# Will this change to a Trainium2 kernel pass its check?

The kernel runs 3 model parts in a row (ditl, mixerb, mamba370) on the 8 cores of one Trainium2 chip. It is written with Tile and Bass and kept as a source tree under src/, which a build step joins into one file. The check builds it, runs it in the instruction-level simulator with the race detector on, and compares the outputs with a reference. The source before the change passes.

## The change

~~~diff
--- a/src/ditl/oproj.py
+++ b/src/ditl/oproj.py
@@ -22,8 +22,8 @@
     v.tensor_tensor(getattr(t, f"xb{half}")[:], f32(k, bank, 256), t.mrows[:, GATE1_BIAS, :], ALU.add).then_inc(k.DVE, 1)
     c.dve += 1
     c.bank[bank] = (k.DVE, c.dve)
-def emit(k, c, half, bt, bo):
-    t, p, v, p0, a0, d0 = k.t, k.pe, k.dve, c.pe, c.act, c.dve
+def emit(k, c, half, bt, bo, between=None):
+    t, p, v, p0, a0 = k.t, k.pe, k.dve, c.pe, c.act
     g = lambda n: getattr(t, n + str(half))
     p.wait_ge(*c.bank[bt])
     for i in range(2):
@@ -33,6 +33,11 @@
         p.transpose(bf16(k, bt)[:, i * 128:i * 128 + 128], g("mixR")[:, i, :], t.id[:]).then_inc(k.PE, 1)
         k.act.wait_ge(k.PE, p0 + 1 + i)
         k.act.copy(g("mixT")[:, :, 16 * i:16 * i + 16], bf16(k, bt)[:, i * 128:i * 128 + 128].rearrange("p (r a) -> p r a", a=16)).then_inc(k.ACT, 1)
+    c.pe, c.act = p0 + 2, a0 + 2
+    c.bank[bt] = (k.ACT, a0 + 2)
+    if between:
+        between(k, c)
+    d0 = c.dve
     wait(k, p, cfg.L_WO)
     p.wait_ge(k.ACT, a0 + 2)
     p.wait_ge(*c.bank[bo])
@@ -40,11 +45,12 @@
         for q in range(4):
             mm = p.matmul(k.banks[32 * q:32 * q + 32, bo, :256], lhsT=g("mixT")[:, r, :], rhs=t.wo[:, r, q * 256:q * 256 + 256], start=r == 0, stop=r == 7)
     mm.then_inc(k.PE, 1)
-    v.wait_ge(k.PE, p0 + 3)
+    c.pe += 1
+    v.wait_ge(k.PE, c.pe)
     v.tensor_tensor(g("x1")[:], f32(k, bo, 256), t.mrows[:, GATE1, :], ALU.mult).then_inc(k.DVE, 1)
     v.wait_ge(k.DVE, d0 + 1)
     v.scalar_tensor_tensor(g("x1")[:], g("x1")[:], 1.0, g("xb")[:], ALU.mult, ALU.add, accum_out=g("nss")[:, 0:1]).then_inc(k.DVE, 1)
-    c.pe, c.act, c.dve = p0 + 3, a0 + 2, d0 + 2
+    c.dve = d0 + 2
     ownernorm.squares(k, c, g("x1")[:], g("nss"), g("nsq")[:])
-    c.bank[bt], c.bank[bo] = (k.ACT, a0 + 2), (k.DVE, d0 + 1)
+    c.bank[bo] = (k.DVE, d0 + 1)
 
--- a/src/main.py
+++ b/src/main.py
@@ -13,11 +13,11 @@
     spec |= {"mamba370_w_z": cols, "mamba370_dt_bias": vec, "mamba370_a_log": vec, "mamba370_skip": vec,
              "mamba370_w_dt": cols, "mamba370_g_o": vec, "mamba370_w_o": rows}
     return spec
-def store(nc, dst, full):
+def store(nc, dst, full, last=None):
     dst = dst.rearrange("(i p) (q c) -> p q i c", p=128, c=256)
     src = full[:].rearrange("p (q i) c -> p q i c", i=2)
-    for i in range(2):
-        nc.sync.dma_start(out=dst[:, :, i, :], in_=src[:, :, i, :])
+    for i, queue in enumerate((nc.sync, last or nc.sync)):
+        queue.dma_start(out=dst[:, :, i, :], in_=src[:, :, i, :])
 def tile_stack_ditl_mixerb_mamba370_kernel(tc, ins, outs):
     nc = tc.nc
     with arena.open_arena(nc, schedule.REGIONS) as (t, banks):
@@ -29,5 +29,5 @@
         store(nc, outs[0][256:512, :], t.y0f1)
         store(nc, outs[0][0:256, :], t.y0f0)
         store(nc, outs[1], t.y1f)
-        store(nc, outs[2], t.y2f)
+        store(nc, outs[2], t.y2f, nc.scalar)
 
--- a/src/schedule.py
+++ b/src/schedule.py
@@ -105,22 +105,24 @@
     own = c.pe
     mod.gathered(k, c)
     qkv.queries(k, c)
-    mod.along_rows(k, c, mod.GATE1, 2)
-    rows1 = (k.ACT, c.act)
-    oproj.prepare(k, c, 1, 3, own, rows1)
-    mod.along_rows(k, c, mod.SCALE2, 5)
-    oproj.emit(k, c, 1, 5, 3)
-    warm.spin(k, c, 2, 1)
+    warm.spin(k, c, 3, 1)
+    def first_gate(k, c):
+        mod.along_rows(k, c, mod.GATE1, 2)
+        c.rows1 = (k.ACT, c.act)
+        oproj.prepare(k, c, 1, 3, own, c.rows1)
+    oproj.emit(k, c, 1, 5, 4, first_gate)
+    mod.along_rows(k, c, mod.SCALE2, 6)
+    warm.spin(k, c, 1, 1)
     norm2.statistics(k, c, 1, 2)
     norm2.emit(k, c, 1, 2, 5)
     attention.prepare(k, c, 0)
     oproj.own_rows(k, c, 0, 5)
-    oproj.prepare(k, c, 0, 5, c.pe, rows1)
+    oproj.prepare(k, c, 0, 5, c.pe, c.rows1)
     mod.along_rows(k, c, mod.GATE2, 6)
     c.rows2 = (k.ACT, c.act)
     finish.prepare(k, c, 1)
     attention.transposes(k, c)
-    warm.spin(k, c, 6, 5)
+    warm.spin(k, c, 3, 5)
     mlp.up(k, c, 1, (2, 3))
     hid = c.hid
     attention.results(k, c, 0)
@@ -203,6 +205,8 @@
     conv.silu(k, c, t.sT[:, put, :], 0, conv.BANK[put])
     conv.silu(k, c, t.sT[:, get, :], 1, conv.BANK[get])
     ready = c.dve
+    gate.tanh(k, c, 0)
+    gate.silu(k, c, 0)
     decay.fades(k, c, 0, 5)
     decay.spread(k, c, 6)
     conv.taps(k, c, v0)
@@ -223,10 +227,8 @@
     decay.fades(k, c, 1, 6)
     link.link(k, c, 0)
     link.values(k, c, 2)
-    gate.tanh(k, c, 0)
     gate.tanh(k, c, 1)
     link.link(k, c, 1)
-    gate.silu(k, c, 0)
     gate.silu(k, c, 1)
     mix.mix(k, c, 0, 3)
     mix.mix(k, c, 1, 4)
~~~

## Review

The change moves oproj's gate rows between the transposes and the matmul, moves gate.tanh and gate.silu of half 0 earlier, and sends the second half of one output store on another queue. What do lines 1 to 80 of src/schedule.py show of the order of calls?

~~~text
$ cat -n src/schedule.py | sed -n '1,80p'
1	from src.common import exchange, setup, stream, warm
2	from src.common.arena import end_of
3	from src.common.exchange import ARRIVED, LEFT
4	from src.common.kit import ALU, start_counts
5	from src.ditl import attention, config as dcfg, finish, mlp, modulation as mod, norm1, norm2, oproj, plan as dplan, qkv
6	from src.mamba370 import config as bcfg, conv, decay, fold as bfold, gate, link, mix, out as bout, plan as bplan, rms
7	from src.mixerb import channel_mlp, channel_norm, config as mcfg, fold as mfold, plan as mplan, token_mix, token_norm
8	RA = (0, dplan.MODULATION)
9	RL = (0, bplan.LATE)
10	RT = (6144, mplan.ROWS)
11	RO = (end_of(RA), dplan.OUT)
12	RF = (RO[0], bplan.FADES)
13	R0 = (end_of(RO), setup.REGION + dplan.WEIGHTS + dplan.SMALL)
14	R1 = (end_of(R0), dplan.EARLY)
15	RM = (end_of(R0), mplan.ACTS)
16	R2 = (max(end_of(R1), end_of(RM)), dplan.of_half(1) + dplan.of_half(0))
17	R3 = (end_of(R2), dplan.RESULT + mplan.WEIGHTS + bplan.WEIGHTS)
18	RB = (R2[0], bplan.ACTS)
19	REGIONS = [RA, RL, RT, RO, RF, R0, R1, RM, R2, R3, RB]
20	ARRIVALS = ["first", "modA", "modB", "mix1a", "mix1b", "mix0a", "mix0b", "h21", "h20", "rs1a", "rs1b", "rs0a", "rs0b", "y01", "y00",
21	            "th0", "th1", "c0a", "c0b", "c1a", "c1b", "xn0", "xn1", "xT", "ba", "bb", "y2"]
22	GATES = ["modA", "mix1b", "h21"]
23	def all_loads(k, pid):
24	    block0, block1 = mcfg.loads(k)
25	    return dcfg.loads(k, pid) + block0 + block1[:2] + bcfg.loads(k, pid) + block1[2:]
26	def emit(k):
27	    c = start_counts(k)
28	    c.wcu, c.turned1 = [0, 0], [0] * 4
29	    t = k.t
30	    static = all_loads(k, 0)
31	    k.at = stream.table([len(b) for b in static])
32	    stream.issue(k, k.act, static, 0, dcfg.ON_ACT)
33	    stream.issue(k, k.sp, static, dcfg.ON_ACT, dcfg.L_WMA)
34	    pid = k.sp.partition_id()
35	    bundles = all_loads(k, pid)
36	    def load(first, last, behind):
37	        k.sp.wait_ge(getattr(k.L, behind), LEFT)
38	        stream.issue(k, k.sp, bundles, first, last)
39	    stream.issue(k, k.sp, bundles, dcfg.L_WMA, dcfg.L_WV)
40	    ditl_front(k, c)
41	    k.sp.wait_ge(k.DVE, c.ident)
42	    load(dcfg.L_WV, dcfg.L_WUP, "modA")
43	    load(dcfg.L_WUP, dcfg.END, "mix1b")
44	    ditl_back(k, c)
45	    k.sp.wait_ge(k.PE, c.mod_read)
46	    load(mcfg.FIRST, mcfg.SECOND, "h21")
47	    x = mixer(k, c)
48	    k.sp.wait_ge(k.X.th0, ARRIVED)
49	    stream.issue(k, k.sp, bundles, mcfg.SECOND, len(bundles))
50	    mamba(k, c, x)
51	    e = k.pool
52	    for n in ("first", "y01", "y00", "xn1", "y2"):
53	        e.wait_ge(getattr(k.X, n), ARRIVED)
54	    e.wait_ge(k.sent, c.sent)
55	    e.wait_ge(k.DVE, c.dve)
56	    e.wait_ge(k.ACT, c.act)
57	    e.wait_ge(k.PE, c.pe)
58	    e.nop().then_inc(k.end, 1)
59	    stored = {"y0f1": "y01", "y0f0": "y00", "y1f": "xn1", "y2f": "y2"}
60	    done = {(getattr(k.X, x), ARRIVED): [getattr(t, n)[:]] for n, x in stored.items()}
61	    done[(k.end, 1)] = [getattr(t, n)[:] for n in vars(t) if n not in stored] + [k.banks[:]]
62	    return done
63	def ditl_front(k, c):
64	    t = k.t
65	    setup.first(k, c)
66	    exchange.gather_slots(k, c, t.heard[:2], t.mhalf[:2], "first")
67	    setup.rest(k, c)
68	    mod.silu_cond(k, c)
69	    norm1.stats_on_act(k, c, 0)
70	    norm1.stats(k, c, 1)
71	    g = c.pool
72	    norm1.stats(k, c, 2)
73	    norm1.scale(k, c, 0, g - 1, k.act, ALU.add)
74	    norm1.scale(k, c, 1, g, k.act)
75	    norm1.stats(k, c, 3)
76	    mod.product(k, c, t.wmA, 2, dcfg.L_WMA, 4)
77	    at = c.pe
78	    mod.columns(k, c, dcfg.L_WMA, t.vrowA2[:], t.vcolA[:, 8:10], 5)
79	    k.dve.wait_ge(k.DVE, c.dve)
80	    mod.send(k, c, t.mineA, t.mA, t.vcolA[:, dcfg.BMA:dcfg.BMA + 2], 4, at, "modA")
~~~

The lines gave the region list and the start of the front half, but not the changed order itself. What do lines 81 to 160 show of the back half, around oproj.prepare, oproj.emit and warm.spin?

~~~text
$ cat -n src/schedule.py | sed -n '81,160p'
81	    warm.spin(k, c, 2, 7)
82	    norm1.scale(k, c, 2, g + 1, None)
83	    norm1.scale(k, c, 3, g + 2, k.act)
84	    norm1.copy_on_dve(k, c, 2)
85	    mod.columns(k, c, dcfg.L_VB, t.vrowB[:], t.vcolB[:, 0:22], 5)
86	    c.vcolB = c.dve
87	    warm.spin(k, c, 2, 7)
88	    norm1.modulate(k, c)
89	    qkv.keys_and_queries(k, c)
90	    qkv.values(k, c, (0,))
91	    attention.scores(k, c, 1)
92	    qkv.values(k, c, (1, 2, 3))
93	    attention.weigh(k, c, 1, second_modulation, qkv.copy_values)
94	def second_modulation(k, c):
95	    t = k.t
96	    mod.product(k, c, t.wmB, 4, dcfg.L_WMB, 0)
97	    c.mod_read = c.pe
98	    mod.columns(k, c, dcfg.L_WMB, t.vrowB2[:], t.vcolB[:, 22:26], 1)
99	    k.dve.wait_ge(k.DVE, c.dve)
100	    mod.send(k, c, t.mineB, t.mB, t.vcolB[:, dcfg.BMB:dcfg.BMB + 4], 0, c.mod_read, "modB")
101	def ditl_back(k, c):
102	    bfold.constants(k, c)
103	    warm.spin(k, c, 2, 5)
104	    oproj.own_rows(k, c, 1, 3)
105	    own = c.pe
106	    mod.gathered(k, c)
107	    qkv.queries(k, c)
108	    mod.along_rows(k, c, mod.GATE1, 2)
109	    rows1 = (k.ACT, c.act)
110	    oproj.prepare(k, c, 1, 3, own, rows1)
111	    mod.along_rows(k, c, mod.SCALE2, 5)
112	    oproj.emit(k, c, 1, 5, 3)
113	    warm.spin(k, c, 2, 1)
114	    norm2.statistics(k, c, 1, 2)
115	    norm2.emit(k, c, 1, 2, 5)
116	    attention.prepare(k, c, 0)
117	    oproj.own_rows(k, c, 0, 5)
118	    oproj.prepare(k, c, 0, 5, c.pe, rows1)
119	    mod.along_rows(k, c, mod.GATE2, 6)
120	    c.rows2 = (k.ACT, c.act)
121	    finish.prepare(k, c, 1)
122	    attention.transposes(k, c)
123	    warm.spin(k, c, 6, 5)
124	    mlp.up(k, c, 1, (2, 3))
125	    hid = c.hid
126	    attention.results(k, c, 0)
127	    mlp.down(k, c, 1, 0, hid, (0, 1))
128	    mlp.down(k, c, 1, 1, hid, (4, 5))
129	    mfold.columns(k, c, 6)
130	    mfold.token_rows(k, c, 0, 2)
131	    oproj.emit(k, c, 0, 7, 6)
132	    finish.emit(k, c, 1, 1)
133	    finish.send(k, c, 1)
134	def mixer(k, c):
135	    t = k.t
136	    x, sums, full, arrival = t.y01[:96, :], t.yss1[:96, :], t.y0f1, k.X.y01
137	    for b in mcfg.BLOCKS:
138	        half0 = c.squared
139	        token_norm.emit(k, c, b, x, sums, 3)
140	        if b == 0:
141	            c.squared = half0
142	            norm2.statistics(k, c, 0, 2)
143	            norm2.emit(k, c, 0, 2, 7)
144	            finish.prepare(k, c, 0)
145	            mfold.bias(k, c, 0, 5)
146	            mfold.gain(k, c, 0)
147	            warm.spin(k, c, 3, 0)
148	        else:
149	            mlp.down(k, c, 0, 0, c.hid0, (2, 3))
150	            mfold.bias(k, c, 1, 5)
151	            mfold.gain(k, c, 1)
152	            bfold.vectors(k, c, 4)
153	            bfold.diagonals(k, c)
154	            bfold.weights(k, c)
155	        token_mix.emit(k, c, b, full, arrival)
156	        warm.spin(k, c, 7, 2)
157	        channel_norm.emit(k, c, b)
158	        warm.spin(k, c, 2, 2)
159	        channel_mlp.emit(k, c, b)
160	        if b == 0:
~~~

The schedule names oproj.prepare and oproj.emit among the changed calls. How does src/ditl/oproj.py prepare its rows, and which banks, counts and waits does emit use before the change?

~~~text
$ cat -n src/ditl/oproj.py | sed -n '1,55p'
1	from src.common import exchange, ownernorm
2	from src.common.kit import ALU, bf16, f32
3	from src.common.stream import wait
4	from src.ditl import config as cfg
5	from src.ditl.modulation import GATE1, GATE1_BIAS
6	def own_rows(k, c, half, bank):
7	    t, p = k.t, k.pe
8	    wait(k, p, cfg.L_PICK)
9	    p.wait_ge(k.DVE, c.blank)
10	    p.wait_ge(*c.bank[bank])
11	    for n in cfg.L_X:
12	        wait(k, p, n)
13	    for i in range(2):
14	        for q in range(4):
15	            mm = p.matmul(k.banks[32 * q:32 * q + 32, bank, :256], lhsT=t.pick[:, 16 - 16 * i:48 - 16 * i], rhs=t.x[:, 2 * half + i, q * 256:q * 256 + 256], start=i == 0, stop=i == 1)
16	    mm.then_inc(k.PE, 1)
17	    c.pe += 1
18	def prepare(k, c, half, bank, at, rows):
19	    t, v = k.t, k.dve
20	    v.wait_ge(k.PE, at)
21	    v.wait_ge(*rows)
22	    v.tensor_tensor(getattr(t, f"xb{half}")[:], f32(k, bank, 256), t.mrows[:, GATE1_BIAS, :], ALU.add).then_inc(k.DVE, 1)
23	    c.dve += 1
24	    c.bank[bank] = (k.DVE, c.dve)
25	def emit(k, c, half, bt, bo):
26	    t, p, v, p0, a0, d0 = k.t, k.pe, k.dve, c.pe, c.act, c.dve
27	    g = lambda n: getattr(t, n + str(half))
28	    p.wait_ge(*c.bank[bt])
29	    for i in range(2):
30	        p.wait_ge(getattr(k.X, f"mix{half}{'ab'[i]}"), exchange.ARRIVED)
31	        if i == 1:
32	            p.wait_ge(k.ACT, a0 + 1)
33	        p.transpose(bf16(k, bt)[:, i * 128:i * 128 + 128], g("mixR")[:, i, :], t.id[:]).then_inc(k.PE, 1)
34	        k.act.wait_ge(k.PE, p0 + 1 + i)
35	        k.act.copy(g("mixT")[:, :, 16 * i:16 * i + 16], bf16(k, bt)[:, i * 128:i * 128 + 128].rearrange("p (r a) -> p r a", a=16)).then_inc(k.ACT, 1)
36	    wait(k, p, cfg.L_WO)
37	    p.wait_ge(k.ACT, a0 + 2)
38	    p.wait_ge(*c.bank[bo])
39	    for r in range(8):
40	        for q in range(4):
41	            mm = p.matmul(k.banks[32 * q:32 * q + 32, bo, :256], lhsT=g("mixT")[:, r, :], rhs=t.wo[:, r, q * 256:q * 256 + 256], start=r == 0, stop=r == 7)
42	    mm.then_inc(k.PE, 1)
43	    v.wait_ge(k.PE, p0 + 3)
44	    v.tensor_tensor(g("x1")[:], f32(k, bo, 256), t.mrows[:, GATE1, :], ALU.mult).then_inc(k.DVE, 1)
45	    v.wait_ge(k.DVE, d0 + 1)
46	    v.scalar_tensor_tensor(g("x1")[:], g("x1")[:], 1.0, g("xb")[:], ALU.mult, ALU.add, accum_out=g("nss")[:, 0:1]).then_inc(k.DVE, 1)
47	    c.pe, c.act, c.dve = p0 + 3, a0 + 2, d0 + 2
48	    ownernorm.squares(k, c, g("x1")[:], g("nss"), g("nsq")[:])
49	    c.bank[bt], c.bank[bo] = (k.ACT, a0 + 2), (k.DVE, d0 + 1)
~~~

oproj.py lines 36 to 49 wait on c.bank[bo], and the changed emit moves the bookkeeping of bank bt before the gate rows. Does modulation.along_rows wait on the banks it takes, and which counts and tiles does it touch?

~~~text
$ cat -n src/ditl/modulation.py | sed -n '1,80p'
1	from src.common import exchange
2	from src.common.kit import ACT, ALU, bf16, f32
3	from src.common.stream import wait
4	from src.ditl import config as cfg
5	def silu_cond(k, c):
6	    t, p0, a0, d0 = k.t, c.pe, c.act, c.dve
7	    wait(k, k.pe, cfg.L_COND)
8	    k.pe.wait_ge(k.DVE, c.ident)
9	    k.pe.transpose(bf16(k, 5, 8), t.vrowA[:], t.id[:8, :8]).then_inc(k.PE, 1)
10	    k.dve.wait_ge(k.PE, p0 + 1)
11	    k.dve.tensor_copy(t.vcolA[:, 0:8], bf16(k, 5, 8)).then_inc(k.DVE, 1)
12	    cond = t.vcolA[:, cfg.COND:cfg.COND + 8]
13	    k.act.wait_ge(k.DVE, d0 + 1)
14	    k.act.activation(t.sg[:], cond, ACT.Tanh, scale=0.5).then_inc(k.ACT, 1)
15	    k.dve.wait_ge(k.ACT, a0 + 1)
16	    k.dve.tensor_scalar(t.sg[:], t.sg[:], 0.5, 0.5, ALU.mult, ALU.add).then_inc(k.DVE, 1)
17	    k.dve.wait_ge(k.DVE, d0 + 2)
18	    k.dve.tensor_tensor(t.sc[:], t.sg[:], cond, ALU.mult).then_inc(k.DVE, 1)
19	    c.pe, c.act, c.dve = p0 + 1, a0 + 1, d0 + 3
20	    c.sc = d0 + 3
21	    c.bank[5] = (k.DVE, d0 + 1)
22	def columns(k, c, load, src, dst, bank):
23	    n = src.shape[0]
24	    wait(k, k.pe, load)
25	    k.pe.wait_ge(*c.bank[bank])
26	    k.pe.transpose(bf16(k, bank, n), src, k.t.id[:n, :n]).then_inc(k.PE, 1)
27	    k.dve.wait_ge(k.PE, c.pe + 1)
28	    k.dve.tensor_copy(dst, bf16(k, bank, n)).then_inc(k.DVE, 1)
29	    c.pe, c.dve = c.pe + 1, c.dve + 1
30	    c.bank[bank] = (k.DVE, c.dve)
31	def product(k, c, w, n, load, bank):
32	    wait(k, k.pe, load)
33	    k.pe.wait_ge(k.DVE, c.sc)
34	    k.pe.wait_ge(*c.bank[bank])
35	    for m in range(n):
36	        for kk in range(8):
37	            mm = k.pe.matmul(f32(k, bank)[:, m:m + 1], lhsT=w[:, kk, m * 128:m * 128 + 128], rhs=k.t.sc[:, kk:kk + 1], start=kk == 0, stop=kk == 7)
38	    mm.then_inc(k.PE, 1)
39	    c.pe += 1
40	def send(k, c, mine, every, bias, bank, at, name):
41	    n = mine.shape[1]
42	    k.dve.wait_ge(k.PE, at)
43	    k.dve.tensor_tensor(mine[:], f32(k, bank, n), bias, ALU.add).then_inc(k.DVE, 1)
44	    c.dve += 1
45	    c.bank[bank] = (k.DVE, c.dve)
46	    k.pool.wait_ge(k.DVE, c.dve)
47	    exchange.gather_slots(k, c, every[:], mine[:], name)
48	GATE1, GATE1_BIAS, SCALE2, SHIFT2, GATE2, GATE2_BIAS = range(6)
49	def gathered(k, c):
50	    t, v, d0 = k.t, k.dve, c.dve
51	    mB = t.mB[:].rearrange("p r n -> p (r n)")
52	    at = lambda j: mB[:, j:j + 8]
53	    v.wait_ge(k.X.modB, exchange.ARRIVED)
54	    v.wait_ge(k.DVE, c.vcolB)
55	    v.tensor_copy(t.mcols[:, GATE1, :], at(cfg.GATE1)).then_inc(k.DVE, 1)
56	    v.tensor_tensor(t.mcols[:, GATE1_BIAS, :], at(cfg.GATE1), t.vcolB[:, cfg.BO:cfg.BO + 8], ALU.mult).then_inc(k.DVE, 1)
57	    v.tensor_scalar(t.mcols[:, SCALE2, :], at(cfg.SCALE2), 1.0, None, ALU.add).then_inc(k.DVE, 1)
58	    v.tensor_copy(t.mcols[:, SHIFT2, :], at(cfg.SHIFT2)).then_inc(k.DVE, 1)
59	    v.tensor_copy(t.mcols[:, GATE2, :], at(cfg.GATE2)).then_inc(k.DVE, 1)
60	    v.tensor_tensor(t.mcols[:, GATE2_BIAS, :], at(cfg.GATE2), t.vcolB[:, cfg.BDN:cfg.BDN + 8], ALU.mult).then_inc(k.DVE, 1)
61	    v.wait_ge(k.DVE, d0 + 6)
62	    v.tensor_copy(t.mhl[:, 0], t.mcols[:]).then_inc(k.DVE, 1)
63	    v.wait_ge(k.DVE, d0 + 7)
64	    v.tensor_tensor(t.mhl[:, 1], t.mcols[:], t.mhl[:, 0], ALU.subtract).then_inc(k.DVE, 1)
65	    c.dve = c.mcols = d0 + 8
66	def along_rows(k, c, first, bank):
67	    t = k.t
68	    k.pe.wait_ge(k.DVE, c.mcols)
69	    k.pe.wait_ge(*c.bank[bank])
70	    for n in range(2):
71	        for f in range(2):
72	            at = n * 256 + f * 128
73	            for term in range(2):
74	                for q in range(4):
75	                    col = t.mhl[:, term, first + n, 2 * q + f:2 * q + f + 1]
76	                    mm = k.pe.matmul(k.banks[32 * q:32 * q + 32, bank, at:at + 128], lhsT=col.to_broadcast([128, 32]), rhs=t.id[:], start=term == 0, stop=term == 1)
77	    mm.then_inc(k.PE, 1)
78	    c.pe += 1
79	    k.act.wait_ge(k.PE, c.pe)
80	    k.act.copy(t.mrows[:, first:first + 2, :].rearrange("p n c -> p (n c)"), f32(k, bank)).then_inc(k.ACT, 1)
~~~

oproj.emit line 48 calls squares from src/common, and along_rows advances counters that emit captured earlier. What does src/common/ownernorm.py do with the ACT, DVE and c.squared counts?

~~~text
$ cat -n src/common/ownernorm.py | sed -n '1,60p'
1	from src.common.kit import ACT, ALU, f32
2	def squares(k, c, x, sums, scratch):
3	    k.act.wait_ge(k.DVE, c.dve)
4	    k.act.activation(scratch, x, ACT.Square, accum_out=sums[:, 1:2]).then_inc(k.ACT, 1)
5	    k.pool.wait_ge(k.DVE, c.dve)
6	    k.pool.tensor_scalar(sums[:, 2:3], sums[:, 0:1], -1.0, None, ALU.mult).then_inc(k.POOL, 1)
7	    c.act, c.pool = c.act + 1, c.pool + 1
8	    c.squared = (c.act, c.pool)
9	def stats(k, c, sums, var, rs, fold, bank):
10	    n, p = sums.shape[0], k.pe
11	    ps = f32(k, bank, 3, n)
12	    p.wait_ge(*c.bank[bank])
13	    p.matmul(ps, lhsT=k.t.epsr[:, 0:n], rhs=k.t.epsr[:, 128:131], start=True, stop=False)
14	    p.wait_ge(k.ACT, c.squared[0])
15	    p.wait_ge(k.POOL, c.squared[1])
16	    p.matmul(ps, lhsT=fold, rhs=sums, start=False, stop=True).then_inc(k.PE, 1)
17	    k.dve.wait_ge(k.PE, c.pe + 1)
18	    k.dve.tensor_scalar(var, ps[:, 2:3], ps[:, 0:1], ps[:, 1:2], ALU.mult, ALU.add).then_inc(k.DVE, 1)
19	    k.pool.wait_ge(k.DVE, c.dve + 1)
20	    k.pool.tensor_tensor(rs, var, k.t.mhalf[:n, 0:1], ALU.pow).then_inc(k.POOL, 1)
21	    c.dve, c.pe, c.pool = c.dve + 1, c.pe + 1, c.pool + 1
22	    c.rs[bank] = c.pool
23	def scaled(k, c, x, rs, gain, shift, mid, out, bank):
24	    v, d0, n = k.dve, c.dve, x.shape[0]
25	    v.scalar_tensor_tensor(mid, x, f32(k, bank, 1, n), gain, ALU.subtract, ALU.mult).then_inc(k.DVE, 1)
26	    v.wait_ge(k.DVE, d0 + 1)
27	    v.wait_ge(k.POOL, c.rs[bank])
28	    v.scalar_tensor_tensor(out, mid, rs, shift, ALU.mult, ALU.add).then_inc(k.DVE, 1)
29	    c.dve = d0 + 2
30	    c.bank[bank] = (k.DVE, d0 + 1)
~~~

The changed schedule moves along_rows of SCALE2 behind emit with bank 6, and norm2 takes bank 5 and the SCALE2 rows. What does src/ditl/norm2.py wait for before it reads mrows?

~~~text
$ cat -n src/ditl/norm2.py | sed -n '1,60p'
1	from src.common import exchange, ownernorm
2	from src.common.kit import bf16
3	from src.ditl.modulation import SCALE2, SHIFT2
4	def statistics(k, c, half, bs):
5	    g = lambda n: getattr(k.t, n + str(half))
6	    ownernorm.stats(k, c, g("nss")[:], g("nvar")[:], g("nrs")[:], k.t.blk4[:].rearrange("p q b -> p (q b)"), bs)
7	def emit(k, c, half, bs, bt):
8	    t, p = k.t, k.pe
9	    g = lambda n: getattr(t, n + str(half))
10	    ownernorm.scaled(k, c, g("x1")[:], g("nrs")[:], t.mrows[:, SCALE2, :], t.mrows[:, SHIFT2, :], g("h2c")[:], g("h2n")[:], bs)
11	    p.wait_ge(k.DVE, c.dve)
12	    p.wait_ge(*c.bank[bt])
13	    for f in range(2):
14	        mm = p.transpose(bf16(k, bt)[:, f * 128:f * 128 + 128], g("h2n")[:, f * 128:f * 128 + 128], t.id[:])
15	    mm.then_inc(k.PE, 1)
16	    c.pe += 1
17	    k.act.wait_ge(k.PE, c.pe)
18	    k.act.copy(g("h2T")[:].rearrange("p (q f) s -> p f q s", f=2), bf16(k, bt, 256).rearrange("p (f q s) -> p f q s", f=2, q=4)).then_inc(k.ACT, 1)
19	    c.act += 1
20	    c.bank[bt] = (k.ACT, c.act)
21	    k.pool.wait_ge(k.ACT, c.act)
22	    exchange.gather_slots(k, c, g("h2")[:], g("h2T")[:].rearrange("p j s -> p (j s)"), f"h2{half}")
~~~

The number of warm.spin rounds changes from 2 and 6 to 3, 1 and 3, and banks move. What does src/common/warm.py write to its bank, and does it wait on or update c.bank?

~~~text
$ cat -n src/common/warm.py | sed -n '1,40p'
1	from src.common.kit import f32
2	def spin(k, c, n, bank):
3	    k.pe.wait_ge(*c.bank[bank])
4	    k.pe.wait_ge(k.DVE, c.ident)
5	    for _ in range(n):
6	        k.pe.matmul(f32(k, bank), lhsT=k.t.id[:], rhs=k.t.ones[:].unsqueeze(1).to_broadcast([128, 4, 128]), start=True, stop=True)
~~~

The changed calls in ditl_back take banks 1, 2, 3, 4, 5 and 6, and warm.spin(k, c, 2, 5), schedule.py line 103, writes bank 5 before them. Which banks and counts does weigh in src/ditl/attention.py set?

~~~text
$ cat -n src/ditl/attention.py | sed -n '1,80p'
1	from src.common import exchange
2	from src.common.kit import ACT, ALU, AX, bf16, f32
3	T_AT, A_AT = (1, 2, 6, 8), (5, 7, 9, 10)
4	M_AT, C_AT, X_AT = (1, 2, 3, 4), (5, 6, 11, 12), (10, 14)
5	T_BANK = (4, 7)
6	def scores(k, c, half):
7	    t, p = k.t, k.pe
8	    p.wait_ge(k.ACT, c.kT)
9	    p.wait_ge(k.DVE, c.qT)
10	    for u in range(4):
11	        i, hs = u // 2, slice(u % 2 * 64, u % 2 * 64 + 64)
12	        q0 = half * 256 + i * 128
13	        p.wait_ge(*c.bank[u])
14	        p.matmul(f32(k, u), lhsT=t.qT[hs, q0:q0 + 128], rhs=t.kT[hs, :], start=True, stop=True).then_inc(k.PE, 1)
15	    c.pe += 4
16	    c.scores = c.pe - 3
17	def weigh(k, c, half, between, behind):
18	    t, p, v, p0, a0, d0 = k.t, k.pe, k.dve, c.pe, c.act, c.dve
19	    g = lambda n: getattr(t, n + str(half))
20	    mx, sm, rc, mix, pr, pT = *(g(n) for n in ("mx", "sm", "rc", "mix")), t.pr, t.pT
21	    def maximum(u):
22	        v.wait_ge(k.PE, c.scores + u)
23	        v.tensor_reduce(mx[:, u:u + 1], f32(k, u), AX.X, ALU.max, negate=True).then_inc(k.DVE, 1)
24	    def exponential(u):
25	        k.act.wait_ge(k.DVE, d0 + M_AT[u])
26	        k.act.activation(pr[:, u, :], f32(k, u), ACT.Exp, bias=mx[:, u:u + 1], accum_out=sm[:, u:u + 1]).then_inc(k.ACT, 1)
27	    def transposed(u):
28	        p.wait_ge(k.ACT, a0 + 1 + u)
29	        p.wait_ge(*(c.bank[T_BANK[u]] if u < 2 else (k.DVE, d0 + C_AT[u - 2])))
30	        for kt in range(4):
31	            mm = p.transpose(bf16(k, T_BANK[u % 2])[:, kt * 128:kt * 128 + 128], pr[:, u, kt * 128:kt * 128 + 128], t.id[:])
32	        mm.then_inc(k.PE, 1)
33	    def copied(u):
34	        v.wait_ge(k.PE, p0 + T_AT[u])
35	        if u >= 2:
36	            v.wait_ge(k.PE, p0 + A_AT[u - 2])
37	        v.tensor_copy(pT[:, 0, u % 2].rearrange("p t c -> p (t c)"), bf16(k, T_BANK[u % 2], 512)).then_inc(k.DVE, 1)
38	    def result(u):
39	        if u == 0:
40	            p.wait_ge(k.ACT, c.val)
41	            p.wait_ge(*c.bank[6])
42	        p.wait_ge(k.DVE, d0 + C_AT[u])
43	        if u == 2:
44	            p.wait_ge(k.DVE, d0 + X_AT[0])
45	        hs = slice(u % 2 * 64, u % 2 * 64 + 64)
46	        for kt in range(4):
47	            mm = p.matmul(f32(k, 6)[:, u * 64:u * 64 + 64], lhsT=pT[:, 0, u % 2, kt, :], rhs=t.val[:, kt, hs], start=kt == 0, stop=kt == 3)
48	        mm.then_inc(k.PE, 1)
49	    def normalized(i):
50	        s = slice(2 * i, 2 * i + 2)
51	        v.wait_ge(k.ACT, a0 + 2 * i + 2)
52	        v.reciprocal(rc[:, s], sm[:, s]).then_inc(k.DVE, 1)
53	        v.wait_ge(k.DVE, d0 + X_AT[i] - 1)
54	        v.wait_ge(k.PE, p0 + A_AT[2 * i + 1])
55	        v.tensor_tensor(mix[:, i, :].rearrange("p (h e) -> p h e", h=2), f32(k, 6)[:, i * 128:i * 128 + 128].rearrange("p (h e) -> p h e", h=2),
56	                        rc[:, s].unsqueeze(2).to_broadcast([128, 2, 64]), ALU.mult).then_inc(k.DVE, 1)
57	        k.pool.wait_ge(k.DVE, d0 + X_AT[i])
58	        exchange.scatter_tile(k, c, g("mixR")[:, i, :], mix[:, i, :], f"mix{half}{'ab'[i]}")
59	    for u in range(4):
60	        maximum(u)
61	        exponential(u)
62	    c.act = a0 + 4
63	    behind(k, c)
64	    transposed(0), transposed(1), copied(0), copied(1)
65	    c.pe, c.dve = p0 + 2, d0 + 6
66	    c.bank[0:4] = [(k.ACT, a0 + 1 + u) for u in range(4)]
67	    between(k, c)
68	    normalized(0), copied(2), copied(3), normalized(1)
69	    result(0), transposed(2), result(1), transposed(3), result(2), result(3)
70	    c.pe, c.dve = p0 + 10, d0 + 14
71	    c.bank[4], c.bank[7], c.bank[6] = (k.DVE, d0 + C_AT[2]), (k.DVE, d0 + C_AT[3]), (k.DVE, d0 + 14)
72	def prepare(k, c, half):
73	    t, p, v, a0, d0 = k.t, k.pe, k.dve, c.act, c.dve
74	    mx, sm = getattr(t, f"mx{half}"), getattr(t, f"sm{half}")
75	    k.pe.wait_ge(k.ACT, c.qT0)
76	    scores(k, c, half)
77	    for u in range(4):
78	        v.wait_ge(k.PE, c.scores + u)
79	        v.tensor_reduce(mx[:, u:u + 1], f32(k, u), AX.X, ALU.max, negate=True).then_inc(k.DVE, 1)
80	        k.act.wait_ge(k.DVE, d0 + 1 + u)
~~~

norm2.emit showed no wait for the ACT copy of SCALE2; ownernorm.stats waits on c.squared[0], which now precedes that copy. Does the tail of along_rows make DVE wait for it?

~~~text
$ cat -n src/ditl/modulation.py | sed -n '78,100p'
78	    c.pe += 1
79	    k.act.wait_ge(k.PE, c.pe)
80	    k.act.copy(t.mrows[:, first:first + 2, :].rearrange("p n c -> p (n c)"), f32(k, bank)).then_inc(k.ACT, 1)
81	    c.act += 1
82	    c.bank[bank] = (k.ACT, c.act)
~~~

The SCALE2 rows lie in t.mrows, which along_rows writes on ACT and ownernorm.scaled takes as gain and shift. Which lines of src name mrows, rows1 or rows2, so that each reader and wait is listed?

~~~text
$ grep -rnE 'mrows|rows1|rows2|SCALE2|SHIFT2' src
src/ditl/config.py:6:GATE1, SHIFT2, SCALE2, GATE2 = 0, 8, 16, 24
src/ditl/norm2.py:3:from src.ditl.modulation import SCALE2, SHIFT2
src/ditl/norm2.py:10:    ownernorm.scaled(k, c, g("x1")[:], g("nrs")[:], t.mrows[:, SCALE2, :], t.mrows[:, SHIFT2, :], g("h2c")[:], g("h2n")[:], bs)
src/ditl/plan.py:13:    ("mcols", [128, 6, 8], F32), ("mhl", [128, 2, 6, 8], BF16), ("mrows", [128, 6, 256], F32), ("pick", [128, 48], BF16),
src/ditl/finish.py:7:    v.wait_ge(*c.rows2)
src/ditl/finish.py:8:    v.tensor_tensor(getattr(t, f"xb2{half}")[:], getattr(t, f"x1{half}")[:], t.mrows[:, GATE2_BIAS, :], ALU.add).then_inc(k.DVE, 1)
src/ditl/finish.py:15:    v.tensor_tensor(g("x2")[:], f32(k, bank, 256), t.mrows[:, GATE2, :], ALU.mult).then_inc(k.DVE, 1)
src/ditl/modulation.py:48:GATE1, GATE1_BIAS, SCALE2, SHIFT2, GATE2, GATE2_BIAS = range(6)
src/ditl/modulation.py:57:    v.tensor_scalar(t.mcols[:, SCALE2, :], at(cfg.SCALE2), 1.0, None, ALU.add).then_inc(k.DVE, 1)
src/ditl/modulation.py:58:    v.tensor_copy(t.mcols[:, SHIFT2, :], at(cfg.SHIFT2)).then_inc(k.DVE, 1)
src/ditl/modulation.py:80:    k.act.copy(t.mrows[:, first:first + 2, :].rearrange("p n c -> p (n c)"), f32(k, bank)).then_inc(k.ACT, 1)
src/ditl/oproj.py:22:    v.tensor_tensor(getattr(t, f"xb{half}")[:], f32(k, bank, 256), t.mrows[:, GATE1_BIAS, :], ALU.add).then_inc(k.DVE, 1)
src/ditl/oproj.py:44:    v.tensor_tensor(g("x1")[:], f32(k, bo, 256), t.mrows[:, GATE1, :], ALU.mult).then_inc(k.DVE, 1)
src/schedule.py:109:    rows1 = (k.ACT, c.act)
src/schedule.py:110:    oproj.prepare(k, c, 1, 3, own, rows1)
src/schedule.py:111:    mod.along_rows(k, c, mod.SCALE2, 5)
src/schedule.py:118:    oproj.prepare(k, c, 0, 5, c.pe, rows1)
src/schedule.py:120:    c.rows2 = (k.ACT, c.act)
~~~

weigh sets c.bank[4] and c.bank[6] at line 71, but qkv.queries runs between it and the changed emit. Which banks do qkv.queries and copy_values use, and what do they record?

~~~text
$ cat -n src/ditl/qkv.py | sed -n '1,70p'
1	from src.common.kit import ACT, ALU, f32
2	from src.common.stream import wait
3	from src.ditl import config as cfg
4	K, V, Q = 4, 5, 6
5	def query_bias(k, c, half, at):
6	    t = k.t
7	    k.dve.wait_ge(k.PE, at)
8	    k.dve.wait_ge(k.DVE, c.vcolB)
9	    k.dve.tensor_scalar(t.qT[:, half * 256:half * 256 + 256], f32(k, Q, 256), t.vcolB[:, cfg.BQ:cfg.BQ + 1], 0.125, ALU.add, ALU.mult).then_inc(k.DVE, 1)
10	    k.dve.tensor_scalar(t.bq8[:], t.vcolB[:, cfg.BQ:cfg.BQ + 1], 0.125, None, ALU.mult).then_inc(k.DVE, 1)
11	    c.qT, c.bq8 = c.dve + 1, c.dve + 2
12	    c.dve += 2
13	    c.bank[Q] = (k.DVE, c.qT)
14	def keys_and_queries(k, c):
15	    t, p, p0, a0 = k.t, k.pe, c.pe, c.act
16	    p.wait_ge(*c.bank[K])
17	    p.wait_ge(*c.bank[Q])
18	    wait(k, p, cfg.L_WK)
19	    wait(k, p, cfg.L_WQ)
20	    for kk in range(8):
21	        p.wait_ge(k.DVE, c.hT + kk)
22	        mk = p.matmul(f32(k, K), lhsT=t.wk[:, kk, :], rhs=t.hT[:, kk, :], start=kk == 0, stop=kk == 7)
23	        mq = p.matmul(f32(k, Q, 256), lhsT=t.wq[:, kk, :], rhs=t.hT[:, kk, 256:512], start=kk == 0, stop=kk == 7)
24	    mk.then_inc(k.PE, 1)
25	    mq.then_inc(k.PE, 1)
26	    k.act.wait_ge(k.PE, p0 + 1)
27	    k.act.wait_ge(k.DVE, c.vcolB)
28	    k.act.activation(t.kT[:], f32(k, K), ACT.Identity, bias=t.vcolB[:, cfg.BK:cfg.BK + 1]).then_inc(k.ACT, 1)
29	    c.pe, c.act = p0 + 2, a0 + 1
30	    c.kT = a0 + 1
31	    c.bank[K] = (k.ACT, a0 + 1)
32	    query_bias(k, c, 1, p0 + 2)
33	def values(k, c, tiles):
34	    t, p = k.t, k.pe
35	    if 0 in tiles:
36	        p.wait_ge(*c.bank[V])
37	        wait(k, p, cfg.L_WV)
38	        wait(k, p, cfg.L_VB)
39	    for tt in tiles:
40	        out = f32(k, V)[:, tt * 128:tt * 128 + 128]
41	        p.matmul(out, lhsT=t.ones[0:1, :], rhs=t.bv[:], start=tt == 0, stop=False)
42	        for kk in range(8):
43	            mm = p.matmul(out, lhsT=t.hT[:, kk, tt * 128:tt * 128 + 128], rhs=t.wv[:, kk, :], start=False, stop=kk == 7 and tt == 3)
44	    if 3 in tiles:
45	        mm.then_inc(k.PE, 1)
46	        c.pe = c.values = c.pe + 1
47	def copy_values(k, c):
48	    t = k.t
49	    k.act.wait_ge(k.PE, c.values)
50	    k.act.copy(t.val[:].rearrange("p t c -> p (t c)"), f32(k, V)).then_inc(k.ACT, 1)
51	    c.act = c.val = c.act + 1
52	    c.bank[V] = (k.ACT, c.act)
53	def queries(k, c):
54	    t, p = k.t, k.pe
55	    p.wait_ge(*c.bank[Q])
56	    for kk in range(8):
57	        mm = p.matmul(f32(k, Q, 256), lhsT=t.wq[:, kk, :], rhs=t.hT[:, kk, 0:256], start=kk == 0, stop=kk == 7)
58	    mm.then_inc(k.PE, 1)
59	    c.pe += 1
60	    k.act.wait_ge(k.PE, c.pe)
61	    k.act.wait_ge(k.DVE, c.bq8)
62	    k.act.activation(t.qT[:, 0:256], f32(k, Q, 256), ACT.Identity, bias=t.bq8[:], scale=0.125).then_inc(k.ACT, 1)
63	    c.act = c.qT0 = c.act + 1
64	    c.bank[Q] = (k.ACT, c.act)
~~~

The mrows grep lists no wait for the SCALE2 copy: ACT does Square, then that copy, while ownernorm.stats waits for its bank, the Square count and a POOL count, none of them the count of that copy. What does the check say of the unordered SCALE2 rows in t.mrows?

## Verdict

1. The change moves along_rows(SCALE2) from before oproj.emit(1) to after it, in bank 6. It writes t.mrows SCALE2 and SHIFT2 on ACT (modulation.py 80).
2. The reader is norm2.emit line 10, through ownernorm.scaled on DVE (lines 25 and 28); the mrows grep shows no wait on that copy.
3. Before, the copy preceded emit's copies on ACT. PE waited for a0+2, DVE for that matmul, so the rows were covered.
4. Now squares, inside emit, takes ACT count a0+4 (two copies, the GATE1 rows, Square), and the SCALE2 copy a0+5. stats waits for c.squared[0], a0+4, and for bank 2, whose count is the GATE1 copy, a0+3. scaled follows PE and POOL, neither of which waits for a0+5. spin(1, 1) waits for bank 1 and for c.ident on DVE; c.bank[6] has no waiter before scaled. The hazard should fire.
5. Counts in emit: c.pe is p0+3 after the gate rows, then p0+4; d0 is read afterwards. That closes the counts.
6. Banks 4 and 6 wait for weigh line 71 and queries line 64. That closes the banks.
7. The unordered pair weighs most.

Forecast: data race.

## The check

~~~text
tile_stack_ditl_mixerb_mamba370.py: 37 modules, 1729 lines
E   concourse.bass_interp.WorkerRaceCondition: Worker process crashed during simulation: 1 (exit code 1), 2 (exit code 1), 3 (exit code 1), 4 (exit code 1), 5 (exit code 1), 6 (exit code 1), 7 (exit code 1), 8 (exit code 1)
E   Worker 1 raised bass_rust.RaceCondition: Single-core race (core 0)
E   READ(timed_kernel/mrows_145) without proper synchronization with prior op WRITE(timed_kernel/mrows_145) which is Activation instruction #21, but this READ is only synchronized with Activation instructions through #20.
E   Prior Instruction I-902 : ACT TensorCopy wait:S[count_pe]>=32 out=[dt.float32@timed_kernel/mrows_145_set+512:[[1536, 128], [1, 512]]] in=[dt.float32@banks_set+3072:[[4096, 128], [1, 512]]]  update:S[count_act]++1 layer=timed_kernel
E   Current Instruction I-915 : DVE TensorScalarPtr out=[dt.float32@timed_kernel/h2c1_182_set:[[256, 128], [1, 256]]] in=[dt.float32@timed_kernel/x11_176_set:[[256, 128], [1, 256]], dt.float32@banks_set+1024:[[4096, 128], [1, 1]], dt.float32@timed_kernel/mrows_145_set+512:[[1536, 128], [1, 256]]] op0=AluOpType.subtract reverse0=False op1=AluOpType.mult reverse1=False apply_transpose=False is_tensor_scalar_addr=False is_scalar_tensor_tensor=True is_tensor_tensor_scan=False negate_second_output=False  update:S[count_dve]++1 layer=timed_kernel
E   Prior WRITE AP: PhysicalAccessPattern(ap=[[1536, 128], [1, 512]], offset=512, dtype=dt.float32, dynamic_ap_info=None, memref='timed_kernel/mrows_145', memsetref='timed_kernel/mrows_145_set', shape_register=None, bass_ap=None)
E   Current READ AP: PhysicalAccessPattern(ap=[[1536, 128], [1, 256]], offset=512, dtype=dt.float32, dynamic_ap_info=None, memref='timed_kernel/mrows_145', memsetref='timed_kernel/mrows_145_set', shape_register=None, bass_ap=None)
E   Shadow view of prior WRITE:697
E   Shadow view of current READ:699
E   Prior Instruction Traceback:
E     File "test_sim_stack_ditl_mixerb_mamba370.py", line 1161, in test_tile_stack_ditl_mixerb_mamba370
E       _rtest()
E     File "test_sim_stack_ditl_mixerb_mamba370.py", line 867, in test_tile_stack_ditl_mixerb_mamba370
E       _ret = tile_stack_ditl_mixerb_mamba370_kernel(tc, ins, outs)
E     File "src/main.py:28, in tile_stack_ditl_mixerb_mamba370_kernel
E       done.update(schedule__emit(k))
E     File "src/schedule.py:44, in schedule__emit
E       schedule__ditl_back(k, c)
E     File "src/schedule.py:114, in schedule__ditl_back
E       ditl_modulation__along_rows(k, c, ditl_modulation__SCALE2, 6)
E     File "src/ditl/modulation.py:80, in ditl_modulation__along_rows
E       k.act.copy(t.mrows[:, first:first + 2, :].rearrange("p n c -> p (n c)"), common_kit__f32(k, bank)).then_inc(k.ACT, 1)
E   Current Instruction Traceback:
E     File "test_sim_stack_ditl_mixerb_mamba370.py", line 1161, in test_tile_stack_ditl_mixerb_mamba370
E       _rtest()
E     File "test_sim_stack_ditl_mixerb_mamba370.py", line 867, in test_tile_stack_ditl_mixerb_mamba370
E       _ret = tile_stack_ditl_mixerb_mamba370_kernel(tc, ins, outs)
E     File "src/main.py:28, in tile_stack_ditl_mixerb_mamba370_kernel
E       done.update(schedule__emit(k))
E     File "src/schedule.py:44, in schedule__emit
E       schedule__ditl_back(k, c)
E     File "src/schedule.py:117, in schedule__ditl_back
E       ditl_norm2__emit(k, c, 1, 2, 5)
E     File "src/ditl/norm2.py:10, in ditl_norm2__emit
E       common_ownernorm__scaled(k, c, g("x1")[:], g("nrs")[:], t.mrows[:, ditl_modulation__SCALE2, :], t.mrows[:, ditl_modulation__SHIFT2, :], g("h2c")[:], g("h2n")[:], bs)
E     File "src/common/ownernorm.py:25, in common_ownernorm__scaled
E       v.scalar_tensor_tensor(mid, x, common_kit__f32(k, bank, 1, n), gain, common_kit__ALU.subtract, common_kit__ALU.mult).then_inc(k.DVE, 1)
E   caused by RuntimeError: in instruction I-915: OpDebugInfo(OpDebugInfoData { op_name: None, tensorizer_id: None, filename: Some("tile_stack_ditl_mixerb_mamba370.py"), lineno: Some(556), bass_funcname: Some("common_ownernorm__scaled"), kernel_name: Some("test_tile_stack_ditl_mixerb_mamba370:timed_kernel"), 
E   (The other workers' errors are in this exception's `raised`, and on stderr.)
1 failed
~~~

## Finding the cause

The check reports a race on mrows: the DVE read at ownernorm.py line 25 is synchronized through Activation instruction #20, while the copy is #21. Does one DVE wait for that count, placed before norm2.emit, let the changed kernel pass?

The message names the DVE read of mrows at ownernorm.py line 25, reached from norm2.emit, against the ACT copy at modulation.py line 80 from along_rows(SCALE2). The change moved along_rows(SCALE2) behind oproj.emit. emit ends with ownernorm.squares, so ACT runs Square first (#20) and the SCALE2 copy next (#21). ownernorm.stats waits for c.squared[0], the count of Square, and for c.bank[2], the count of the earlier GATE1 copy. DVE follows PE and POOL, hence reaches #20 alone. Before the change the copy stood ahead of emit's copies on ACT, and the matmul's wait for a0+2 carried it to DVE. Moving the line in src/schedule.py set the race off.

~~~diff
--- a/src/schedule.py
+++ b/src/schedule.py
@@ -114,6 +114,7 @@
     mod.along_rows(k, c, mod.SCALE2, 6)
     warm.spin(k, c, 1, 1)
     norm2.statistics(k, c, 1, 2)
+    k.dve.wait_ge(k.ACT, c.act)
     norm2.emit(k, c, 1, 2, 5)
     attention.prepare(k, c, 0)
     oproj.own_rows(k, c, 0, 5)
~~~

The kernel likely passes. At the new wait c.act is the count of the SCALE2 copy, since warm.spin and ownernorm.stats do not advance c.act; PE runs the rows before stats, so no cycle arises. The unread store ordering remains a small risk.

~~~text
tile_stack_ditl_mixerb_mamba370.py: 37 modules, 1730 lines
Relative error of output 0 in the simulator: 2.307e-03
Relative error of output 1 in the simulator: 5.151e-03
Relative error of output 2 in the simulator: 6.833e-03
1 passed
~~~

## Why

In src/schedule.py the change moves along_rows(SCALE2) behind oproj.emit(1). The ACT copy into mrows (modulation.py line 80) now follows the Square that ownernorm.squares issues at the end of emit. ownernorm.stats has PE wait for c.squared[0], the count of that Square, and DVE wait for PE, so the DVE read of mrows in ownernorm.scaled, line 25, is ordered behind Square but not behind the copy. The check raised RaceCondition: the copy is Activation instruction #21, the read is synchronized through #20. With one added line, k.dve.wait_ge(k.ACT, c.act) before norm2.emit, and the rest of the change kept, the check passed.

To carry away: the read of the SCALE2 rows held where DVE's waits, direct or through PE, reached an ACT count at or after the copy, and failed where they stopped one count short.

Read before the verdict: src/schedule.py:1-80, src/schedule.py:81-160, src/ditl/oproj.py:1-55, src/ditl/modulation.py:1-80, src/common/ownernorm.py:1-60, src/ditl/norm2.py:1-60, src/common/warm.py:1-40, src/ditl/attention.py:1-80, src/ditl/modulation.py:78-100, src/ditl/qkv.py:1-70.
